# Will this change to a Trainium2 kernel pass its check?

The kernel runs 3 model parts in a row (ditl, santa, persimmon) on the 8 cores of one Trainium2 chip. It is written with Tile and Bass and kept as a source tree under src/, which a build step joins into one file. The check builds it, runs it in the instruction-level simulator with the race detector on, and compares the outputs with a reference. The source before the change passes.

## The change

~~~diff
--- a/src/ditl/ffn.py
+++ b/src/ditl/ffn.py
@@ -32,19 +32,24 @@
     nc, a, c, work = env.nc, env.arena, env.consts, env.santa.work
     fold.weights(env, env.santa)
     with section(env, "a_down", 1) as s:
+        banks = [a.bank((0, 1, 5)[i])[:, 0 : cols.stop - cols.start] for i, cols in enumerate(out.PARTS)]
+        def product(i, k):
+            w = env.stream.get(f"a_down{k // 4}")
+            return nc.tensor.matmul(banks[i], hidden(m)[k // 8][:, k % 8, :], w[:, k % 4, out.PARTS[i]], start=False, stop=k == 31)
         for i, cols in enumerate(out.PARTS):
-            bank = a.bank(i)[:, 0 : cols.stop - cols.start]
-            bias.start(nc, bank, c.ones, m.brow, 1, cols)
-            for k in range(32):
-                w = env.stream.get(f"a_down{k // 4}")
-                last = nc.tensor.matmul(bank, hidden(m)[k // 8][:, k % 8, :], w[:, k % 4, cols], start=False, stop=k == 31)
-                if cols is out.PARTS[-1] and k % 4 == 3:
-                    s.pe.up(last)
-                    s.free(s.pe, w)
-            if cols is not out.PARTS[-1]:
+            bias.start(nc, banks[i], c.ones, m.brow, 1, cols)
+        for k in range(24):
+            for i in range(3):
+                last = product(i, k)
+            if k % 4 == 3:
                 s.pe.up(last)
-            out.residual(env, m, s, m.y, m.x1, cols, bank, m.gate1)
+                s.free(s.pe, env.stream.get(f"a_down{k // 4}"))
+        for i, cols in enumerate(out.PARTS):
+            for k in range(24, 32):
+                last = product(i, k)
+            s.pe.up(last)
+            out.residual(env, m, s, m.y, m.x1, cols, banks[i], m.gate1)
             norm.stats(nc, s, m.y[:, cols], work, i)
-        s.free(s.pe, *hidden(m), m.brow, c.ones)
-        s.free(s.dve, m.tmp, m.x1, m.gate1, m.y, work, *a.banks(0, 2))
+        s.free(s.pe, *hidden(m), m.brow, c.ones, *(env.stream.get(f"a_down{j}") for j in (6, 7)))
+        s.free(s.dve, m.tmp, m.x1, m.gate1, m.y, work, *a.banks(0, 5))
 
--- a/src/ditl/layer.py
+++ b/src/ditl/layer.py
@@ -48,7 +48,9 @@
         weights.mod(env, 1)
         weights.out(env)
         weights.up(env, range(0, 8))
+        weights.down(env, (0,))
         attention.run(env, m)
+        weights.down(env, (1,))
         exchange.gather(cc, 3, m.z1[:], m.part1[:], "R i f -> S R (i f)")
         for g, mix in enumerate((m.mix0, m.mix1)):
             exchange.scatter(cc, 4, m.mixes[:, :, g, :], mix[:], "R p (S i) -> S p R i", wait=g == 1, acquire=m.mixes[:])
@@ -64,7 +66,6 @@
     warm.up(env, 4, 7)
     env.stream.hold()
     santa_weights.projections(env)
-    weights.down(env, range(0, 2))
     load_next(env)
     ffn.up(env, m)
     weights.down(env, range(2, 8))
--- a/src/ditl/weights.py
+++ b/src/ditl/weights.py
@@ -14,5 +14,5 @@
         part = (512 * j, 512 * j + 512)
         env.stream.load(f"a_up{j}", [128, 8, 512], lambda t, part=part: [(t[:], tiled(env.ins["ditl_w_up"], 0, 8, part))], slot=(10, 11, 0, 1, 2, 3, 4, 5)[j])
 def down(env, js):
-    rows(env, "down", (6, 7, 10, 11, 0, 1, 2, 3), js)
+    rows(env, "down", (7, 6, 10, 11, 0, 1, 2, 3), js)
 
--- a/src/santa/attention.py
+++ b/src/santa/attention.py
@@ -39,7 +39,7 @@
     def mix(self, i):
         nc, m, s, t = self.nc, self.m, self.s, ITEMS[i][0]
         bank = self.env.arena.bank(6 + i % 2)[:, 0:128]
-        nc.tensor.wait_ge(s.dve.sem, max(self.out[i], self.last[i - 2], self.rest.values if i == 0 else 0))
+        nc.tensor.wait_ge(s.dve.sem, max(self.out[i], self.last[i - 2], self.rest.values))
         if i == 1:
             nc.tensor.wait_ge(s.act.sem, self.rest.queries[0])
         for j in range(t + 1):
--- a/src/santa/layer.py
+++ b/src/santa/layer.py
@@ -15,13 +15,15 @@
     weights.out(env, range(4))
 def attention_half(env):
     tc, m, x = env.tc, env.santa, env.ditl.y
-    with tc.collective(replica_groups=ALL, shared_outs=[m.xs0[:], m.xs1[:], m.mixes[:]], sems=3) as cc:
+    with tc.collective(replica_groups=ALL, shared_outs=[m.xs0[:], m.xs1[:], m.kvs[:], m.mixes[:]], sems=4) as cc:
         warm.up(env, 2, 7)
         ln.first(env, m, x)
-        for slot, (g, xs) in enumerate(((1, m.xs1), (0, m.xs0))):
-            exchange.gather(cc, slot, xs[:], m.xt[:, g], "R p k i -> S p R k i")
+        exchange.gather(cc, 0, m.xs1[:], m.xt[:, 1], "R p k i -> S p R k i")
         env.pack_b.out(env.nc, m.cols[:], "b_q", "b_m")
         fold.bias_out(env, m)
+        qkv.keys_values(env, m)
+        exchange.gather(cc, 1, m.kvs[:], m.kv[:], "R p k t -> S p R k t")
+        exchange.gather(cc, 2, m.xs0[:], m.xt[:, 0], "R p k i -> S p R k i")
         env.stream.hold()
         weights.out(env, range(4, 8))
         weights.up(env, (0, 1))
@@ -30,12 +32,11 @@
         env.stream.hold()
         weights.up(env, (2, 3))
         persimmon_weights.keys(env)
-        warm.up(env, 14, 3)
+        warm.up(env, 12, 3)
         qkv.later(env, m)
-        qkv.keys(env, m)
         attention.run(env, m)
         for g, mix in ((1, m.mix1), (0, m.mix0)):
-            exchange.scatter(cc, 2, m.mixes[:, :, :, 64 * g : 64 * g + 48], mix[:], "R p h (S i) -> S p R h i", wait=g == 0, acquire=m.mixes[:])
+            exchange.scatter(cc, 3, m.mixes[:, :, :, 64 * g : 64 * g + 48], mix[:], "R p h (S i) -> S p R h i", wait=g == 0, acquire=m.mixes[:])
     warm.up(env, 16, 3)
     at = {name: env.pack_b.at[name][0] for name in env.pack_b.at}
     with tc.collective(replica_groups=ALL, shared_outs=[env.y0_all[:, :, :], m.h2s1[:]], sems=2) as cc:
--- a/src/santa/plan.py
+++ b/src/santa/plan.py
@@ -15,6 +15,8 @@
     "xt": ([128, 2, 8, 48], BF16, A + 40 * KB),
     "xs0": ([128, 8, 8, 48], BF16, A + 12 * KB),
     "xs1": ([128, 8, 8, 48], BF16, A + 18 * KB),
+    "kv": ([128, 2, 96], BF16, A + 42 * KB),
+    "kvs": ([128, 8, 2, 96], BF16, A + 64 * KB),
     "q": ([128, 2, 768], BF16, A + 28 * KB),
     "kt": ([128, 768], BF16, A + 31 * KB),
     "vt": ([128, 768], BF16, A + 32 * KB + 512),
@@ -26,8 +28,8 @@
     "nm": ([128, 12], F32, A + 52 * KB + 512),
     "sums": ([128, 12], F32, A + 52 * KB + 576),
     "rec": ([128, 12], F32, A + 52 * KB + 640),
-    "mix0": ([128, 2, 384], BF16, A + 64 * KB),
-    "mix1": ([128, 2, 384], BF16, A + 65 * KB + 512),
+    "mix0": ([128, 2, 384], BF16, A + 67 * KB),
+    "mix1": ([128, 2, 384], BF16, A + 68 * KB + 512),
     "x1": ([128, 2048], F32, A + 12 * KB),
     "xn2": ([128, 2048], BF16, A + 20 * KB),
     "h2": ([128, 2, 16, 48], BF16, A + 24 * KB),
--- a/src/santa/qkv.py
+++ b/src/santa/qkv.py
@@ -1,56 +1,61 @@
 from src.common.section import section
-from src.common.types import ACT, ADD, BF16, MUL
+from src.common.types import ACT, BF16
 from src.santa import config as cfg
-Q0, Q1, K, V = range(4)
-def project(env, m, s, g, i, b, eng, go=False):
-    nc, xs, bank, cols = env.nc, (m.xs0, m.xs1)[g], env.arena.bank(b)[:, 0:384], slice(384 * g, 384 * g + 384)
+def keys_values(env, m):
+    nc, a = env.nc, env.arena
+    with section(env, "b_kv", 1) as s:
+        for i in range(2):
+            ps = a.bank(4 + i)[:, 0:96]
+            for k in range(8):
+                last = nc.tensor.matmul(ps, m.wf[:, k, 256 + 128 * i : 384 + 128 * i], m.xt[:, :, k, :], start=k == 0, stop=k == 7)
+            n, bias = s.pe.up(last), m.bias[:, 2 + i : 3 + i]
+            (nc.vector, nc.scalar)[i].wait_ge(s.pe.sem, n)
+            if i == 0:
+                s.dve.up(nc.vector.tensor_scalar_add(m.kv[:, i, :], ps, bias))
+            else:
+                s.act.up(nc.scalar.activation(m.kv[:, i, :], ps, ACT.Identity, bias=bias))
+        s.free(s.pe, m.wf, m.xt)
+        s.free(s.dve, m.kv, m.bias, *a.banks(4))
+        s.free(s.act, m.kv, m.bias, *a.banks(5))
+def queries(env, m, s, g, h, b, go=False):
+    nc, xs, bank = env.nc, (m.xs0, m.xs1)[g], env.arena.bank(b)[:, 0:384]
     for k in range(8):
-        last = nc.tensor.matmul(bank, m.wf[:, k, 128 * i : 128 * i + 128], xs[:, :, k, :], start=k == 0, stop=k == 7)
+        last = nc.tensor.matmul(bank, m.wf[:, k, h * 128 : (h + 1) * 128], xs[:, :, k, :], start=k == 0, stop=k == 7)
         if go and k == 0:
             env.stream.go(nc.tensor)
-    out, scale, bias = (m.q[:, 0, cols], m.q[:, 1, cols], m.kt[:, cols], m.vt[:, cols])[i], cfg.SCALE if i < K else 1.0, m.bias[:, i : i + 1]
-    eng.wait_ge(s.pe.sem, s.pe.up(last))
-    if eng is nc.vector:
-        return s.dve.up(nc.vector.tensor_scalar(out=out, in0=bank, scalar1=scale, scalar2=bias, op0=MUL, op1=ADD))
-    return s.act.up(nc.scalar.activation(out, bank, ACT.Identity, bias=bias, scale=scale))
-def turn_values(env, m, s, g, count, n, bank):
-    nc = env.nc
-    nc.tensor.wait_ge(count.sem, n)
-    for t in range(3):
-        last = nc.tensor.transpose(bank[:, 128 * t : 128 * t + 128], m.vt[:, 384 * g + 128 * t : 384 * g + 128 * t + 128], env.consts.ident[:])
-    nc.vector.wait_ge(s.pe.sem, s.pe.up(last))
-    return s.dve.up(nc.vector.tensor_copy(m.v[:, 3 * g : 3 * g + 3, :], bank.rearrange("p (t f) -> p t f", t=3)))
+    nc.scalar.wait_ge(s.pe.sem, s.pe.up(last))
+    return s.act.up(nc.scalar.activation(m.q[:, h, g * 384 : (g + 1) * 384], bank, ACT.Identity, bias=m.bias[:, h : h + 1], scale=cfg.SCALE))
 def later(env, m):
-    nc, a, c = env.nc, env.arena, env.consts
-    with section(env, "b_qkv1") as s:
-        project(env, m, s, 1, K, 4, nc.scalar)
-        s.free(s.act, *a.banks(4))
-        n = project(env, m, s, 1, V, 5, nc.vector)
-        s.free(s.dve, *a.banks(5))
-        project(env, m, s, 1, Q0, 6, nc.scalar)
-        turn_values(env, m, s, 1, s.dve, n, a.bank(0).bitcast(BF16)[:, 0:384])
-        project(env, m, s, 1, Q1, 7, nc.vector)
-        s.free(s.pe, m.xs1, m.wf, m.vt, c.ident)
-        s.free(s.act, m.kt, m.q, m.bias, *a.banks(6))
-        s.free(s.dve, m.vt, m.v, m.q, m.bias, *a.banks(0, 7))
-def keys(env, m):
     nc, a = env.nc, env.arena
-    with section(env, "b_k0", 1) as s:
-        project(env, m, s, 0, K, 5, nc.scalar, go=True)
-        s.free(s.pe, m.xs0, m.wf)
-        s.free(s.act, m.kt, m.bias, *a.banks(5))
+    with section(env, "b_q1") as s:
+        for h in range(2):
+            queries(env, m, s, 1, h, 4 + h)
+            s.free(s.act, *a.banks(4 + h))
+        s.free(s.pe, m.xs1, m.wf)
+        s.free(s.act, m.q, m.bias)
+    with section(env, "b_order", 1) as s:
+        for g in range(2):
+            for i, (dst, copy, up) in enumerate(((m.kt, nc.scalar.copy, s.act), (m.vt, nc.vector.tensor_copy, s.dve))):
+                src = m.kvs[:, :, i, g * 48 : (g + 1) * 48]
+                up.up(copy(dst[:, g * 384 : (g + 1) * 384].rearrange("p (r i) -> p r i", r=8), src))
+        s.free(s.act, m.kt, m.kvs)
+        s.free(s.dve, m.vt, m.kvs)
 class Rest:
     def __init__(self, env, m, s):
-        self.env, self.m, self.s, self.bank, self.queries = env, m, s, env.arena.bank, [0, 0]
+        self.env, self.m, self.s, self.queries, self.values = env, m, s, [0, 0], 0
     def step(self, i):
-        env, m, s, act = self.env, self.m, self.s, self.env.nc.scalar
+        env, m, s, nc = self.env, self.m, self.s, self.env.nc
         if i == 1:
-            self.vt = project(env, m, s, 0, V, 6, act)
-        if i == 2:
-            self.values = turn_values(env, m, s, 0, s.act, self.vt, self.bank(6).bitcast(BF16)[:, 640:1024])
-            self.queries[0] = project(env, m, s, 0, Q0, 7, act)
+            ps = env.arena.bank(6).bitcast(BF16)[:, 0:768]
+            for t in range(6):
+                last = nc.tensor.transpose(ps[:, t * 128 : (t + 1) * 128], m.vt[:, t * 128 : (t + 1) * 128], env.consts.ident[:])
+            nc.vector.wait_ge(s.pe.sem, s.pe.up(last))
+            self.values = s.dve.up(nc.vector.tensor_copy(m.v[:], ps.rearrange("p (t f) -> p t f", t=6)))
+            s.free(s.pe, m.vt)
+        if i == 3:
+            self.queries[0] = queries(env, m, s, 0, 0, 7, go=True)
         if i == 4:
-            self.queries[1] = project(env, m, s, 0, Q1, 1, act)
-            s.free(s.pe, m.xs0, m.wf, m.vt)
-            s.free(s.act, m.vt, m.bias)
+            self.queries[1] = queries(env, m, s, 0, 1, 1)
+            s.free(s.pe, m.xs0, m.wf)
+            s.free(s.act, m.bias)
 
~~~

## Review

The change moves the santa key and value projection before the gather, adds tiles kv and kvs, and reorders the down weights and their banks. The first question is which tiles in src/santa/plan.py share the bytes of kv, kvs, mix0 and mix1.

~~~text
$ cat -n src/santa/plan.py | sed -n '1,70p'
1	from src.common.types import BF16, F32, KB
2	A = 4 * KB
3	T = A + 196 * KB
4	TABLE = {
5	    "wf": ([128, 8, 512], BF16, A + 44 * KB),
6	    "ga": ([128, 2, 2, 8], BF16, A + 58 * KB + 512),
7	    "ga32": ([128, 2, 2, 8], F32, A + 58 * KB + 576),
8	    "fold": ([128, 2, 256], F32, A + 59 * KB),
9	    "rows": ([44, 128], BF16, A + 96 * KB),
10	    "cols": ([128, 44], F32, T + 6688),
11	    "bias": ([128, 4], F32, T + 6880),
12	    "work": ([128, 64], F32, A + 8 * KB),
13	    "brow": ([128, 1024], BF16, A),
14	    "xn": ([128, 1024], BF16, A + 6 * KB),
15	    "xt": ([128, 2, 8, 48], BF16, A + 40 * KB),
16	    "xs0": ([128, 8, 8, 48], BF16, A + 12 * KB),
17	    "xs1": ([128, 8, 8, 48], BF16, A + 18 * KB),
18	    "q": ([128, 2, 768], BF16, A + 28 * KB),
19	    "kt": ([128, 768], BF16, A + 31 * KB),
20	    "vt": ([128, 768], BF16, A + 32 * KB + 512),
21	    "v": ([128, 6, 128], BF16, A + 34 * KB),
22	    "mixes": ([128, 8, 2, 128], BF16, A + 36 * KB),
23	    "p": ([128, 3, 768], BF16, A + 18 * KB),
24	    "pt": ([128, 2, 768], BF16, A + 24 * KB),
25	    "mixq": ([128, 2, 128], BF16, A + 52 * KB),
26	    "nm": ([128, 12], F32, A + 52 * KB + 512),
27	    "sums": ([128, 12], F32, A + 52 * KB + 576),
28	    "rec": ([128, 12], F32, A + 52 * KB + 640),
29	    "mix0": ([128, 2, 384], BF16, A + 64 * KB),
30	    "mix1": ([128, 2, 384], BF16, A + 65 * KB + 512),
31	    "x1": ([128, 2048], F32, A + 12 * KB),
32	    "xn2": ([128, 2048], BF16, A + 20 * KB),
33	    "h2": ([128, 2, 16, 48], BF16, A + 24 * KB),
34	    "h2s1": ([128, 8, 16, 48], BF16, A + 40 * KB),
35	    "h2s0": ([128, 8, 16, 48], BF16, A + 52 * KB),
36	    **{f"hid{g}{i}": ([128, 2, 384], BF16, A + (28 + 6 * g) * KB + 1536 * i) for g in range(2) for i in range(4)},
37	    "part0": ([128, 3, 512], BF16, A + 20 * KB),
38	    "part1": ([128, 3, 512], BF16, A + 23 * KB),
39	    "part2": ([128, 3, 512], BF16, A),
40	    **{f"z{i}": ([128, 3, 512], BF16, A + (64 + 3 * i) * KB) for i in range(4)},
41	    **{f"y{i}": ([128, 512], BF16, A + (4 + i) * KB) for i in range(4)},
42	}
~~~

The plan puts wf at A+44 KB, xt at A+40 KB, fold at A+59 KB, z0 at A+64 KB, and old mix0 and mix1 at A+64 and A+65.5 KB. Next question: in which order does src/santa/layer.py run its sections and collectives?

~~~text
$ cat -n src/santa/layer.py | sed -n '1,75p'
1	from src.common import exchange, warm
2	from src.common.types import ALL
3	from src.ditl import layer as ditl
4	from src.persimmon import layer as persimmon
5	from src.persimmon import weights as persimmon_weights
6	from src.santa import attention, ffn, fold, ln, out, plan, qkv, weights
7	def load(env):
8	    env.santa = env.arena.table("b", plan.TABLE)
9	    env.pack_b = fold.load(env, env.santa)
10	    env.nc.vector.memset(env.santa.mixes[:], 0.0)
11	def early(env):
12	    nc, m = env.nc, env.santa
13	    env.pack_b.turn(nc, env.arena.bank(3), env.consts.ident)
14	    fold.bias(env, m)
15	    weights.out(env, range(4))
16	def attention_half(env):
17	    tc, m, x = env.tc, env.santa, env.ditl.y
18	    with tc.collective(replica_groups=ALL, shared_outs=[m.xs0[:], m.xs1[:], m.mixes[:]], sems=3) as cc:
19	        warm.up(env, 2, 7)
20	        ln.first(env, m, x)
21	        for slot, (g, xs) in enumerate(((1, m.xs1), (0, m.xs0))):
22	            exchange.gather(cc, slot, xs[:], m.xt[:, g], "R p k i -> S p R k i")
23	        env.pack_b.out(env.nc, m.cols[:], "b_q", "b_m")
24	        fold.bias_out(env, m)
25	        env.stream.hold()
26	        weights.out(env, range(4, 8))
27	        weights.up(env, (0, 1))
28	        out.load(env, m)
29	        persimmon.load(env)
30	        env.stream.hold()
31	        weights.up(env, (2, 3))
32	        persimmon_weights.keys(env)
33	        warm.up(env, 14, 3)
34	        qkv.later(env, m)
35	        qkv.keys(env, m)
36	        attention.run(env, m)
37	        for g, mix in ((1, m.mix1), (0, m.mix0)):
38	            exchange.scatter(cc, 2, m.mixes[:, :, :, 64 * g : 64 * g + 48], mix[:], "R p h (S i) -> S p R h i", wait=g == 0, acquire=m.mixes[:])
39	    warm.up(env, 16, 3)
40	    at = {name: env.pack_b.at[name][0] for name in env.pack_b.at}
41	    with tc.collective(replica_groups=ALL, shared_outs=[env.y0_all[:, :, :], m.h2s1[:]], sems=2) as cc:
42	        ditl.finish(env, cc, 1)
43	        out.run(env, m, x, (at["g_m"], at["b_m"]))
44	        exchange.gather(cc, 0, m.h2s1[:], m.h2[:, 1], "R p k i -> S p R k i")
45	    env.b_up = at["b_up"]
46	    persimmon.coefficients(env)
47	    persimmon.turn_keys(env)
48	    out.add_bias(env, m)
49	    warm.up(env, 4, 3)
50	def down(env, cc, slot, g, nb):
51	    m = env.santa
52	    part = ffn.down(env, m, g, nb)
53	    exchange.scatter(cc, slot, getattr(m, f"z{nb}")[:], part[:], "R (S i) t f -> S (R i) t f", i=16)
54	def add_up(env, cc, slot, g, nb, which):
55	    m, dst = env.santa, env.y1[g][nb]
56	    y = ffn.add_up(env, m, g, nb, which, env.persimmon.work if g else None)
57	    exchange.to_core_0(env, cc, slot, [dst[r] for r in range(8)], y, dst)
58	def store(env, g, nb):
59	    cols = slice(nb * 512, (nb + 1) * 512)
60	    with exchange.on_core_0(env):
61	        env.nc.sync.dma_start(out=env.outs[1][384 * g : 384 * g + 384, cols].rearrange("(r i) f -> r i f", i=48), in_=env.y1[g][nb])
62	def block_1(env):
63	    tc, m, stream = env.tc, env.santa, env.stream
64	    stream.hold()
65	    weights.down(env)
66	    landing = [m.h2s0[:], m.z0[:], m.z1[:], m.z2[:], m.z3[:], env.y1[1][0:2]]
67	    with tc.collective(replica_groups=ALL, shared_outs=landing, sems=7) as cc:
68	        for part in range(4):
69	            ffn.up(env, m, 1, part, env.b_up, hold_pool=part == 0)
70	            stream.pause()
71	            if part == 0:
72	                exchange.gather(cc, 6, m.h2s0[:], m.h2[:, 0], "R p k i -> S p R k i")
73	        ditl.store(env, (0,))
74	        for nb in range(4):
75	            down(env, cc, nb, 1, nb)
~~~

The santa plan gives the byte offsets of the santa tiles and no stream slot. Which files and lines define or use the stream, its slots and its hold and go calls?

~~~text
$ grep -rnE 'stream\.(hold|go|load|get)|class Stream|slot=|def slot|def hold|def go' src
src/ditl/layer.py:47:        env.stream.hold()
src/ditl/layer.py:65:    env.stream.hold()
src/ditl/mod.py:20:    nc, c, n, w = env.nc, env.consts, TILES[part], env.stream.get(f"a_mod{part}")
src/ditl/weights.py:4:    env.stream.load(f"a_mod{part}", [128, cols.stop - cols.start], lambda t: [(t[:], env.ins["ditl_w_mod"][:, cols])], slot=(0, 6)[part])
src/ditl/weights.py:7:        env.stream.load(f"a_{name}{j}", [128, 4, 1024], lambda t, j=j: [(t[:], tiled(env.ins[f"ditl_w_{name}"], 4 * j, 4))], slot=slots[j])
src/ditl/weights.py:9:    env.stream.load("a_qkv", [128, 3, 8, 128], lambda t: [(t[:, i], env.ins[f"ditl_w_{n}"].rearrange("(p k) c -> p k c", k=8)) for i, n in enumerate("qkv")], slot=2)
src/ditl/weights.py:15:        env.stream.load(f"a_up{j}", [128, 8, 512], lambda t, part=part: [(t[:], tiled(env.ins["ditl_w_up"], 0, 8, part))], slot=(10, 11, 0, 1, 2, 3, 4, 5)[j])
src/ditl/ffn.py:13:            ps, w, hid = a.bank(4 + j % 4), env.stream.get(f"a_up{j}"), hidden(m)[j // 2]
src/ditl/ffn.py:39:                w = env.stream.get(f"a_down{k // 4}")
src/ditl/qkv.py:15:    nc, a, c, w = env.nc, env.arena, env.consts, env.stream.get("a_qkv")
src/ditl/qkv.py:51:                self.env.stream.go(nc.tensor)
src/ditl/out.py:16:    ws = [env.stream.get(f"a_o{j}") for j in range(2)]
src/ditl/out.py:25:                env.stream.go(nc.tensor)
src/common/stream.py:6:class Stream:
src/common/stream.py:12:    def hold(self):
src/common/stream.py:20:    def go(self, engine):
src/santa/layer.py:25:        env.stream.hold()
src/santa/layer.py:30:        env.stream.hold()
src/santa/layer.py:64:    stream.hold()
src/santa/fold.py:14:    nc, wkv, wq = env.nc, env.stream.get("b_kv"), env.stream.get("b_q")
src/santa/fold.py:28:    nc, wkv, wq, ps = env.nc, env.stream.get("b_kv"), env.stream.get("b_q"), env.arena.bank(6)
src/santa/weights.py:3:    ins, load, shape = env.ins, env.stream.load, dict(p=128, k=8)
src/santa/weights.py:4:    load("b_kv", [128, 2, 2, 8, 128], lambda t: [(t[:, i], ins[n].rearrange("(h p k) c -> p h k c", **shape)) for i, n in enumerate(("santa_w_k", "santa_w_v"))], slot=8)
src/santa/weights.py:5:    load("b_q", [128, 2, 8, 256], lambda t: [(t[:], ins["santa_w_q"].rearrange("(h p k) c -> p h k c", **shape))], slot=9)
src/santa/weights.py:8:        env.stream.load(f"b_o{j}", [128, 2, 2048], lambda t, j=j: [(t[:], tiled(env.ins["santa_w_o"], 2 * j, 2))], slot=4 + j)
src/santa/weights.py:11:        env.stream.load(f"b_up{j}", [128, 4, 1024], lambda t, j=j: [(t[:], tiled(env.ins["santa_w_up"], 4 * j, 4))], slot=j)
src/santa/weights.py:14:        env.stream.load(f"b_down{j}", [128, 2, 2048], lambda t, j=j: [(t[:], tiled(env.ins["santa_w_down"], 2 * j, 2))], slot=4 + j)
src/santa/ffn.py:7:    ws = [env.stream.get(f"b_up{j}") for j in range(4)]
src/santa/ffn.py:20:                env.stream.go(nc.tensor)
src/santa/ffn.py:24:        env.stream.go(nc.tensor)
src/santa/ffn.py:30:    ws = [env.stream.get(f"b_down{j}") for j in range(4)]
src/santa/ffn.py:40:        env.stream.go(nc.tensor)
src/santa/ffn.py:52:            env.stream.go(nc.tensor)
src/santa/qkv.py:10:            env.stream.go(nc.tensor)
src/santa/out.py:15:    ws = [env.stream.get(f"b_o{j}") for j in range(8)]
src/santa/out.py:23:                    env.stream.go(nc.tensor)
src/persimmon/proj.py:6:    wq, wk, wv = (env.stream.get(f"c_w{n}") for n in "qkv")
src/persimmon/values.py:18:            v = env.stream.get(f"c_v{g // 8}")
src/persimmon/weights.py:4:        env.stream.load(f"c_k{j}", [128, 8, 512], lambda t, j=j: [(t[:], w[:, 8 * j : 8 * j + 8, :])], slot=12 + j)
src/persimmon/weights.py:8:        env.stream.load(f"c_v{j}", [128, 8, 512], lambda t, j=j: [(t[:], w[:, 8 * j : 8 * j + 8, :])], slot=8 + j)
(45 lines in all)
~~~

The read of src/santa/layer.py showed the order of the santa half, with two holds before qkv.later; the grep pointed to src/common/stream.py. How do hold, go and a slot's load work, and on which engine and semaphore?

~~~text
$ cat -n src/common/stream.py | sed -n '1,75p'
1	from src.common.types import BF16, KB
2	SLOT = 8 * KB
3	SLOTS = 12
4	RING = 104 * KB
5	CACHE = 80 * KB
6	class Stream:
7	    def __init__(self, env):
8	        self.env, self.loads = env, {}
9	        self.sems = [env.tc.alloc_semaphore(f"slot{i}") for i in range(SLOTS + 3)]
10	        self.gate, self.held, self.opened, self.passed = env.tc.alloc_semaphore("gate"), 0, 0, 0
11	        self.paused = env.tc.alloc_semaphore("paused")
12	    def hold(self):
13	        self.held += 1
14	    def pause(self):
15	        self.held += 1
16	        self.passed = self.held
17	        with self.env.tc.tile_critical(name="pause", done={(self.paused, 1): []}):
18	            self.env.nc.sync.wait_ge(self.gate, self.held)
19	            self.env.nc.sync.nop().then_inc(self.paused, 1)
20	    def go(self, engine):
21	        self.opened += 1
22	        engine.nop().then_inc(self.gate, 1)
23	    def load(self, name, shape, srcs, slot):
24	        at = RING + slot * SLOT if slot < SLOTS else CACHE + (slot - SLOTS) * SLOT
25	        t = self.env.arena.place(f"w_{name}", shape, BF16, at)
26	        parts, done, sem = srcs(t), {}, self.sems[slot]
27	        with self.env.tc.tile_critical(name=f"load_{name}", done=done):
28	            if self.passed < self.held:
29	                self.passed = self.held
30	                self.env.nc.sync.wait_ge(self.gate, self.held)
31	            for view, src in parts:
32	                self.env.nc.sync.dma_start(out=view, in_=src).then_inc(sem, 16)
33	            done[(sem, 16 * len(parts))] = [t[:]]
34	        self.loads[name] = t
35	        return t
36	    def get(self, name):
37	        return self.loads[name]
~~~

The stream places each slot below 12 at 104 KB plus 8 KB times its number, so slot 6 is at 152 KB and slot 7 at 160 KB. The change alters the wait in mix of src/santa/attention.py. What order do the tensor, vector and scalar engines follow in that file, and who calls Rest.step and when?

~~~text
$ cat -n src/santa/attention.py | sed -n '1,80p'
1	from src.common.section import section
2	from src.common.types import ACT, AX, BF16, MAX
3	from src.santa import qkv
4	ITEMS = [(t, h) for t in (5, 4, 3, 2, 1, 0) for h in (0, 1)]
5	N = len(ITEMS)
6	class Attention:
7	    def __init__(self, env, m, s):
8	        self.env, self.m, self.s, self.nc, self.c = env, m, s, env.nc, env.consts
9	        zero = [0] * (N + 5)
10	        self.maxed, self.weighed, self.turned, self.out, self.mixed, self.normed, self.back, self.last = (list(zero) for _ in range(8))
11	        self.rest = qkv.Rest(env, m, s)
12	    def scores(self, i):
13	        nc, m, s, c, (t, h) = self.nc, self.m, self.s, self.c, ITEMS[i]
14	        pair, n = self.env.arena.bank(2 * (i % 2), 2), (t + 1) * 128
15	        q = m.q[:, h, t * 128 : (t + 1) * 128]
16	        nc.tensor.wait_ge(s.act.sem, max(self.weighed[i - 2], self.rest.queries[h] if t < 3 else 0))
17	        for lo in range(0, n, 512):
18	            hi, bank = min(lo + 512, n), pair[:, lo // 512, :]
19	            last = nc.tensor.matmul(bank[:, : hi - lo], q, m.kt[:, lo:hi], start=True, stop=hi < n)
20	        last = nc.tensor.matmul(bank[:, n - 128 - lo : n - lo], c.ident[:], c.causal_t[:], start=False, stop=True)
21	        nc.vector.wait_ge(s.pe.sem, s.pe.up(last))
22	        flat = pair.rearrange("p b f -> p (b f)")[:, :n]
23	        self.maxed[i] = s.dve.up(nc.vector.tensor_reduce(out=m.nm[:, i : i + 1], in_=flat, axis=AX, op=MAX, negate=True))
24	        nc.scalar.wait_ge(s.dve.sem, self.maxed[i])
25	        nc.scalar.wait_ge(s.pe.sem, self.turned[i - 3])
26	        self.weighed[i] = s.act.up(nc.scalar.activation(m.p[:, i % 3, :n], flat, ACT.Exp, bias=m.nm[:, i : i + 1], accum_out=m.sums[:, i : i + 1]))
27	    def turn(self, i):
28	        nc, m, s, c, n = self.nc, self.m, self.s, self.c, (ITEMS[i][0] + 1) * 128
29	        bank = self.env.arena.bank(4 + i % 2).bitcast(BF16)
30	        nc.tensor.wait_ge(s.act.sem, self.weighed[i])
31	        nc.tensor.wait_ge(s.dve.sem, self.out[i - 2])
32	        for j in range(0, n, 128):
33	            last = nc.tensor.transpose(bank[:, j : j + 128], m.p[:, i % 3, j : j + 128], c.ident[:])
34	        self.turned[i] = s.pe.up(last)
35	        nc.vector.wait_ge(s.act.sem, self.weighed[i])
36	        s.dve.up(nc.vector.reciprocal(m.rec[:, i : i + 1], m.sums[:, i : i + 1]))
37	        nc.vector.wait_ge(s.pe.sem, self.turned[i])
38	        self.out[i] = s.dve.up(nc.vector.tensor_copy(m.pt[:, i % 2, :n], bank[:, :n]))
39	    def mix(self, i):
40	        nc, m, s, t = self.nc, self.m, self.s, ITEMS[i][0]
41	        bank = self.env.arena.bank(6 + i % 2)[:, 0:128]
42	        nc.tensor.wait_ge(s.dve.sem, max(self.out[i], self.last[i - 2], self.rest.values if i == 0 else 0))
43	        if i == 1:
44	            nc.tensor.wait_ge(s.act.sem, self.rest.queries[0])
45	        for j in range(t + 1):
46	            last = nc.tensor.matmul(bank, m.pt[:, i % 2, j * 128 : (j + 1) * 128], m.v[:, j, :], start=j == 0, stop=j == t)
47	        self.mixed[i] = s.pe.up(last)
48	        nc.scalar.wait_ge(s.pe.sem, self.mixed[i])
49	        nc.scalar.wait_ge(s.dve.sem, self.out[i])
50	        self.normed[i] = s.act.up(nc.scalar.activation(m.mixq[:, i % 2, :], bank, ACT.Copy, scale=m.rec[:, i : i + 1]))
51	    def finish(self, i):
52	        nc, m, s, c, (t, h) = self.nc, self.m, self.s, self.c, ITEMS[i]
53	        bank = self.env.arena.bank(6 + i % 2).bitcast(BF16)[:, 512:640]
54	        nc.tensor.wait_ge(s.act.sem, self.normed[i])
55	        self.back[i] = s.pe.up(nc.tensor.transpose(bank, m.mixq[:, i % 2, :], c.ident[:]))
56	        nc.vector.wait_ge(s.pe.sem, self.back[i])
57	        mix = (m.mix0, m.mix1)[t // 3]
58	        self.last[i] = s.dve.up(nc.vector.tensor_copy(mix[:, h, (t % 3) * 128 : (t % 3 + 1) * 128], bank))
59	        if i in (5, 11):
60	            s.free(s.dve, mix)
61	def run(env, m):
62	    c = env.consts
63	    with section(env, "b_attention") as s:
64	        a = Attention(env, m, s)
65	        for i in range(N + 4):
66	            for step, at in ((a.scores, i), (a.turn, i - 2), (a.mix, i - 3), (a.finish, i - 4)):
67	                if 0 <= at < N:
68	                    step(at)
69	            a.rest.step(i)
70	        banks = env.arena.banks
71	        s.free(s.pe, m.q, m.kt, m.v, m.p, m.pt, m.mixq, c.ident, c.causal_t)
72	        s.free(s.dve, m.v, m.sums, m.rec, m.pt, *banks(6, 7))
73	        s.free(s.dve, *banks(4, 5), at=a.out[N - 1])
74	        s.free(s.act, m.q, *banks(0, 2), at=a.weighed[N - 1])
75	        s.free(s.act, m.p, m.nm, m.sums, m.rec, m.mixq)
~~~

The first stream load traced after a hold makes the sync engine wait for the gate. Hazards so far: a_down1 in slot 6 over a_mod1, slot 7 bytes, banks 0, 1, 5 in ffn, xs0 order against the gate, kv and kvs bytes. When does src/ditl/mod.py read a_mod1?

~~~text
$ cat -n src/ditl/mod.py | sed -n '1,75p'
1	from src.common.section import section
2	from src.common.types import ACT, ADD, MUL
3	from src.ditl import config as cfg
4	TILES = (16, 32)
5	def load(env, m):
6	    env.nc.scalar.dma_start(out=m.cond[:], in_=env.ins["ditl_cond"][:, :])
7	def load_first(env, m):
8	    env.nc.sync.dma_start(out=m.bm1[:], in_=env.ins["ditl_b_mod"][0:2048].rearrange("(h p k) -> p h k", p=128, k=8))
9	def load_gates(env, m):
10	    for g, first in enumerate((cfg.GATE1, cfg.GATE2)):
11	        env.nc.sync.dma_start(out=m.bgate[:, g, :], in_=env.ins["ditl_b_mod"][first : first + 1024].unsqueeze(0))
12	def silu(env, m):
13	    nc, c, ps = env.nc, env.consts, env.arena.bank(1)[:, 0:1]
14	    nc.scalar.activation(m.th[:], m.cond[:], ACT.Tanh, scale=0.5)
15	    nc.vector.tensor_scalar(out=m.th[:], in0=m.th[:], scalar1=1.0, scalar2=0.5, op0=ADD, op1=MUL)
16	    nc.vector.tensor_tensor(out=m.srow[:], in0=m.th[:], in1=m.cond[:], op=MUL)
17	    nc.tensor.matmul(ps, m.srow[:], c.ones[0:1, 0:1], start=True, stop=True)
18	    nc.vector.tensor_copy(m.sc[:], ps)
19	def partial(env, m, s, part, ps, t):
20	    nc, c, n, w = env.nc, env.consts, TILES[part], env.stream.get(f"a_mod{part}")
21	    rows = (m.part0, m.part1)[part]
22	    for i in range(n):
23	        last = nc.tensor.matmul(ps[:, i : i + 1], w[:, i * 128 : (i + 1) * 128], m.sc[:], start=True, stop=True)
24	    nc.vector.wait_ge(s.pe.sem, s.pe.up(last))
25	    nc.tensor.wait_ge(s.dve.sem, s.dve.up(nc.vector.tensor_copy(m.own[:, 0:n], ps[:, 0:n])))
26	    k = s.pe.up(nc.tensor.transpose(t[0:n], m.own[:, 0:n], c.ident32[:]))
27	    s.free(s.pe, w, m.sc, m.own, c.ident32)
28	    yield
29	    nc.vector.wait_ge(s.pe.sem, k)
30	    s.dve.up(nc.vector.tensor_copy(rows[:], t[0:n]))
31	    s.free(s.dve, m.own, rows)
32	def first_columns(env, m, s, ps):
33	    nc, c = env.nc, env.consts
34	    for h in range(2):
35	        for k in range(8):
36	            last = nc.tensor.matmul(ps[:, 8 * h + k : 8 * h + k + 1], m.z0[:, 1024 * h + k : 1024 * h + 1024 : 8], c.ones[0:8, 0:1], start=True, stop=True)
37	    nc.vector.wait_ge(s.pe.sem, s.pe.up(last))
38	    s.dve.up(nc.vector.tensor_tensor(out=m.sh[:], in0=ps[:, 0:8], in1=m.bm1[:, 0], op=ADD))
39	    s.dve.up(nc.vector.scalar_tensor_tensor(out=m.cols[:, 0:8], in0=ps[:, 8:16], scalar=1.0, in1=m.bm1[:, 1], op0=ADD, op1=ADD))
40	def columns(env, m, which):
41	    nc, c, n, z = env.nc, env.consts, TILES[1], m.z1
42	    ps, first = env.arena.bank(0), 16
43	    with section(env, "a_columns1", which) as s:
44	        for i in range(n):
45	            last = nc.tensor.matmul(ps[:, i : i + 1], z[:, i * 128 : (i + 1) * 128], c.ones[0:8, 0:1], start=True, stop=True)
46	        nc.vector.wait_ge(s.pe.sem, s.pe.up(last))
47	        k = s.dve.up(nc.vector.tensor_tensor(out=m.cols[:, first : first + n], in0=ps[:, 0:n], in1=m.bmod[:, first : first + n], op=ADD))
48	        nc.vector.wait_ge(s.dve.sem, k)
49	        scale = m.cols[:, cfg.C_SCALE2 : cfg.C_SCALE2 + 8]
50	        s.dve.up(nc.vector.tensor_scalar_add(scale, scale, 1.0))
51	        s.free(s.pe, z, c.ones, *env.arena.banks(0))
52	        s.free(s.dve, m.cols, m.bmod, *env.arena.banks(0))
53	def gate(env, m, g, which):
54	    nc, c, a, first = env.nc, env.consts, env.arena, (cfg.GATE1, cfg.GATE2)[g] - 2048
55	    out = (m.gate0, m.gate1)[g]
56	    with section(env, f"a_gate{g}", which) as s:
57	        for half in range(2):
58	            bank, cols = a.bank(4 + half), slice(first + half * 512, first + half * 512 + 512)
59	            nc.tensor.matmul(bank, c.ones[0:8, :], m.z1[:, cols], start=True, stop=False)
60	            n = s.pe.up(nc.tensor.matmul(bank, c.ones[0:1, :], m.bgate[:, g, half * 512 : (half + 1) * 512], start=False, stop=True))
61	            nc.scalar.wait_ge(s.pe.sem, n)
62	            s.act.up(nc.scalar.copy(out[:, half * 512 : (half + 1) * 512], bank))
63	        s.free(s.pe, m.z1, m.bgate, c.ones, *a.banks(4, 5))
64	        s.free(s.act, out, *a.banks(4, 5))
~~~

The partial step frees a_mod1 at mod.py line 27 on the tensor engine, and TILES gives part 1 as 32 columns of 128, so slot 6 holds 8 KB. Which other lines place memory, and who emits layer steps?

~~~text
$ grep -rnE '\.place\(|\.table\(|slots|(rows|tiled)\(env|alloc_|early\(|load_next|half\(|block_1' src
src/ditl/layer.py:8:    runs = tokens.own_rows(env.ins["ditl_x"], env.pid)
src/ditl/layer.py:24:def attention_half(env):
src/ditl/layer.py:26:    m = env.ditl = env.arena.table("a", plan.TABLE)
src/ditl/layer.py:45:        attention.early(env, m)
src/ditl/layer.py:58:def feed_forward_half(env, load_next):
src/ditl/layer.py:68:    load_next(env)
src/ditl/layer.py:79:        for p, n, rows in (tokens.all_rows(env.outs[0])[i] for i in parts):
src/ditl/attention.py:51:def half(env, m, s, g):
src/ditl/attention.py:61:def early(env, m):
src/ditl/attention.py:63:        half(env, m, s, 0)
src/ditl/attention.py:69:        read = half(env, m, s, 1)
src/ditl/weights.py:5:def rows(env, name, slots, js=None):
src/ditl/weights.py:6:    for j in js if js is not None else range(len(slots)):
src/ditl/weights.py:7:        env.stream.load(f"a_{name}{j}", [128, 4, 1024], lambda t, j=j: [(t[:], tiled(env.ins[f"ditl_w_{name}"], 4 * j, 4))], slot=slots[j])
src/ditl/weights.py:11:    rows(env, "o", (8, 9))
src/ditl/weights.py:15:        env.stream.load(f"a_up{j}", [128, 8, 512], lambda t, part=part: [(t[:], tiled(env.ins["ditl_w_up"], 0, 8, part))], slot=(10, 11, 0, 1, 2, 3, 4, 5)[j])
src/ditl/weights.py:17:    rows(env, "down", (6, 7, 10, 11, 0, 1, 2, 3), js)
src/schedule.py:5:    ditl.attention_half(env)
src/schedule.py:6:    ditl.feed_forward_half(env, santa.load)
src/schedule.py:7:    santa.early(env)
src/schedule.py:8:    santa.attention_half(env)
src/schedule.py:9:    santa.block_1(env)
src/common/arena.py:10:        pairs = [nc.alloc_psum_tensor(f"pair{i}", [P, 2, BANK], F32) for i in range(2)]
src/common/arena.py:11:        self.psum = [pairs[0], pairs[0], pairs[1], pairs[1], *(nc.alloc_psum_tensor(f"bank{i}", [P, 1, BANK], F32) for i in range(4, 8))]
src/common/arena.py:17:        return self.nc.alloc_sbuf_tensor_at(name, list(shape), dtype, offset=self.base + at)
src/common/arena.py:21:            setattr(out, name, self.place(f"{layer}_{name}", shape, dtype, at))
src/common/stream.py:9:        self.sems = [env.tc.alloc_semaphore(f"slot{i}") for i in range(SLOTS + 3)]
src/common/stream.py:10:        self.gate, self.held, self.opened, self.passed = env.tc.alloc_semaphore("gate"), 0, 0, 0
src/common/stream.py:11:        self.paused = env.tc.alloc_semaphore("paused")
src/common/stream.py:25:        t = self.env.arena.place(f"w_{name}", shape, BF16, at)
src/common/consts.py:23:    nc, c = env.nc, env.arena.table("const", TABLE)
src/common/env.py:6:        self.sems = [[tc.alloc_semaphore(f"{e}{i}") for e in ENGINES] for i in range(2)]
src/santa/layer.py:8:    env.santa = env.arena.table("b", plan.TABLE)
src/santa/layer.py:11:def early(env):
src/santa/layer.py:16:def attention_half(env):
src/santa/layer.py:62:def block_1(env):
src/santa/weights.py:8:        env.stream.load(f"b_o{j}", [128, 2, 2048], lambda t, j=j: [(t[:], tiled(env.ins["santa_w_o"], 2 * j, 2))], slot=4 + j)
src/santa/weights.py:11:        env.stream.load(f"b_up{j}", [128, 4, 1024], lambda t, j=j: [(t[:], tiled(env.ins["santa_w_up"], 4 * j, 4))], slot=j)
src/santa/weights.py:14:        env.stream.load(f"b_down{j}", [128, 2, 2048], lambda t, j=j: [(t[:], tiled(env.ins["santa_w_down"], 2 * j, 2))], slot=4 + j)
src/persimmon/layer.py:5:    m = env.persimmon = env.arena.table("c", plan.TABLE)
(44 lines in all)
~~~

The change takes bank 5 with banks 0 and 1 in src/ditl/ffn.py. Which banks does ffn.up hold, and what did down free before?

~~~text
$ cat -n src/ditl/ffn.py | sed -n '1,55p'
1	from src.common import bias, norm
2	from src.common.section import section
3	from src.common.types import ACT
4	from src.ditl import out
5	from src.santa import fold
6	def hidden(m):
7	    return [getattr(m, f"hid{i}") for i in range(4)]
8	def up(env, m):
9	    nc, a = env.nc, env.arena
10	    with section(env, "a_up") as s:
11	        freed = []
12	        for j in range(8):
13	            ps, w, hid = a.bank(4 + j % 4), env.stream.get(f"a_up{j}"), hidden(m)[j // 2]
14	            if j >= 4:
15	                nc.tensor.wait_ge(s.act.sem, freed[j - 4])
16	            for i in range(4):
17	                for k in range(8):
18	                    last = nc.tensor.matmul(ps[:, i * 128 : (i + 1) * 128], w[:, k, i * 128 : (i + 1) * 128], m.h2[:, k, :], start=k == 0, stop=k == 7)
19	            nc.scalar.wait_ge(s.pe.sem, s.pe.up(last))
20	            s.free(s.pe, w)
21	            for i in range(4):
22	                n = 4 * j + i
23	                s.act.up(nc.scalar.activation(hid[:, n % 8, :], ps[:, i * 128 : (i + 1) * 128], ACT.Gelu_apprx_tanh, bias=m.bmod[:, 48 + n : 49 + n]))
24	            freed.append(s.act.n)
25	            if j >= 4:
26	                s.free(s.act, *a.banks(4 + j % 4))
27	            if j % 2:
28	                s.free(s.act, hid)
29	        s.free(s.pe, m.h2)
30	        s.free(s.act, m.bmod)
31	def down(env, m):
32	    nc, a, c, work = env.nc, env.arena, env.consts, env.santa.work
33	    fold.weights(env, env.santa)
34	    with section(env, "a_down", 1) as s:
35	        for i, cols in enumerate(out.PARTS):
36	            bank = a.bank(i)[:, 0 : cols.stop - cols.start]
37	            bias.start(nc, bank, c.ones, m.brow, 1, cols)
38	            for k in range(32):
39	                w = env.stream.get(f"a_down{k // 4}")
40	                last = nc.tensor.matmul(bank, hidden(m)[k // 8][:, k % 8, :], w[:, k % 4, cols], start=False, stop=k == 31)
41	                if cols is out.PARTS[-1] and k % 4 == 3:
42	                    s.pe.up(last)
43	                    s.free(s.pe, w)
44	            if cols is not out.PARTS[-1]:
45	                s.pe.up(last)
46	            out.residual(env, m, s, m.y, m.x1, cols, bank, m.gate1)
47	            norm.stats(nc, s, m.y[:, cols], work, i)
48	        s.free(s.pe, *hidden(m), m.brow, c.ones)
49	        s.free(s.dve, m.tmp, m.x1, m.gate1, m.y, work, *a.banks(0, 2))
~~~

The changed down interleaves three accumulations. Which tensors do a.bank(5) and a.banks(0, 5) name in src/common/arena.py, and does a free of bank 0 cover its pair?

~~~text
$ cat -n src/common/arena.py | sed -n '1,40p'
1	from src.common.types import F32, KB, P
2	SLAB = 207 * KB
3	BANK = 512
4	class Arena:
5	    def __init__(self, nc, stack):
6	        self.nc = nc
7	        self.base = -(-nc.sbuf_base // 32) * 32
8	        self.slab = stack.enter_context(nc.sbuf_tensor("slab", [P, SLAB // 4], F32))
9	        assert nc.sbuf_base == self.base + SLAB
10	        pairs = [nc.alloc_psum_tensor(f"pair{i}", [P, 2, BANK], F32) for i in range(2)]
11	        self.psum = [pairs[0], pairs[0], pairs[1], pairs[1], *(nc.alloc_psum_tensor(f"bank{i}", [P, 1, BANK], F32) for i in range(4, 8))]
12	    def place(self, name, shape, dtype, at):
13	        size = 4 if dtype == F32 else 2
14	        for d in shape[1:]:
15	            size *= d
16	        assert at % 32 == 0 and at + size <= SLAB, (name, at, size)
17	        return self.nc.alloc_sbuf_tensor_at(name, list(shape), dtype, offset=self.base + at)
18	    def table(self, layer, rows):
19	        out = Table()
20	        for name, (shape, dtype, at) in rows.items():
21	            setattr(out, name, self.place(f"{layer}_{name}", shape, dtype, at))
22	        return out
23	    def bank(self, i, n=1):
24	        return self.psum[i][:, :, :] if n == 2 else self.psum[i][:, i % 2 if i < 4 else 0, :]
25	    def banks(self, *which):
26	        return list({id(self.psum[i]): self.psum[i] for i in which}.values())
27	class Table:
28	    pass
~~~

Bank 5 is its own tensor, while banks 0 and 1 are one pair. A slot 6 load for a_down1 stands after attention.run, so the a_mod1 read must have come before it. Where does src/ditl/attention.py run mod.partial for part 1 and which banks and engines does it use?

~~~text
$ cat -n src/ditl/attention.py | sed -n '45,100p'
45	        for i in range(4):
46	            last = nc.tensor.transpose(t[:, i * 128 : (i + 1) * 128], m.mixq[:, 4 * g + i, :], c.ident[:])
47	        nc.scalar.wait_ge(s.pe.sem, s.pe.up(last))
48	        s.act.up(nc.scalar.copy(mix[:], t))
49	        s.free(s.act, mix)
50	    return Unit([score(i) for i in range(4)], [maxima(i) for i in range(4)], turn, shift, [key(j) for j in range(8)], weigh, norm, after if h else None)
51	def half(env, m, s, g):
52	    nc, read = env.nc, []
53	    for p in range(2):
54	        pair = env.arena.bank(2 * p, 2)
55	        for b in range(2):
56	            q = m.q[:, 0, 0].rearrange("p r i -> p (r i)")[:, (2 * p + b) * 128 : (2 * p + b + 1) * 128]
57	            last = nc.tensor.matmul(pair[:, b, :], q, m.k[:, 0, g].rearrange("p r i -> p (r i)"), start=True, stop=True)
58	        nc.vector.wait_ge(s.pe.sem, s.pe.up(last))
59	        read.append(s.dve.up(nc.vector.tensor_reduce(out=m.mx[:, g, 2 * p : 2 * p + 2], in_=pair, axis=AX, op=MAX, negate=True)))
60	    return read
61	def early(env, m):
62	    with section(env, "a_early", 1) as s:
63	        half(env, m, s, 0)
64	        s.free(s.pe, m.q, m.k, *env.arena.banks(0, 2))
65	        s.free(s.dve, m.mx, *env.arena.banks(0, 2))
66	def run(env, m):
67	    nc, c = env.nc, env.consts
68	    def first(s):
69	        read = half(env, m, s, 1)
70	        qkv.last(env, m, s)
71	        nc.vector.wait_ge(s.dve.sem, read[1])
72	        return read, s.dve.up(nc.vector.tensor_tensor(out=m.mw[:, 0, 64:68], in0=m.mx[:, 0], in1=m.mx[:, 1], op=MIN))
73	    with section(env, "a_attention", 1) as s:
74	        ps, late = env.arena.bank(7), []
75	        early = {
76	            (0, 2): lambda: late.append(mod.partial(env, m, s, 1, ps[:, 264:296], ps[:, 296:424])) or next(late[0]),
77	            (0, 4): lambda: next(late[0], None),
78	        }
79	        p = Pipeline(env, s, cfg.SCALE)
80	        p.run([unit(env, m, g, h) for g in range(2) for h in range(2)], first, early, lambda: [warm.one(env, 0) for _ in range(3)])
81	        s.free(s.pe, m.q, m.k, m.v, m.pt, m.mw, m.mixq, c.ident, c.ones, c.blocks, *env.arena.banks(*range(8)))
82	        s.free(s.dve, m.q, m.mw, m.mx, m.rec, m.mixq, c.blocks, *env.arena.banks(6, 7))
83	        s.free(s.dve, *env.arena.banks(0, 2), at=max(p.read))
84	        s.free(s.act, m.pt, *env.arena.banks(4, 5), at=max(p.freed))
85	        s.free(s.act, *env.arena.banks(6, 7))
~~~

The down change leans on PARTS, on residual and on bank order. How many parts are there in src/ditl/out.py, what count does residual wait for, and when do the go calls come?

~~~text
$ cat -n src/ditl/out.py | sed -n '1,65p'
1	from src.common import bias, norm, warm
2	from src.common.section import section
3	from src.common.types import ADD, MUL
4	from src.ditl import ln
5	PARTS = (slice(0, 512), slice(512, 768), slice(768, 1024))
6	def residual(env, m, s, out, x, cols, bank, gate):
7	    nc = env.nc
8	    nc.vector.wait_ge(s.pe.sem, s.pe.n)
9	    n = s.dve.up(nc.vector.tensor_tensor(out=m.tmp[:, cols], in0=bank, in1=gate[:, cols], op=MUL))
10	    nc.vector.wait_ge(s.dve.sem, n)
11	    n = s.dve.up(nc.vector.tensor_tensor(out=out[:, cols], in0=m.tmp[:, cols], in1=x[:, cols], op=ADD))
12	    nc.vector.wait_ge(s.dve.sem, n)
13	    return n
14	def run(env, m):
15	    nc, a, c = env.nc, env.arena, env.consts
16	    ws = [env.stream.get(f"a_o{j}") for j in range(2)]
17	    with section(env, "a_out", 1) as s:
18	        for i, cols in enumerate(PARTS):
19	            bank = a.bank((0, 1, 6)[i])[:, 0 : cols.stop - cols.start]
20	            bias.start(nc, bank, c.ones, m.brow, 0, cols)
21	            for r in range(8):
22	                last = nc.tensor.matmul(bank, m.mixes[:, r].rearrange("p g i -> p (g i)"), ws[r // 4][:, r % 4, cols], start=False, stop=r == 7)
23	            s.pe.up(last)
24	            if i == 0:
25	                env.stream.go(nc.tensor)
26	            residual(env, m, s, m.x1, m.x, cols, bank, m.gate0)
27	            norm.stats(nc, s, m.x1[:, cols], m.work, i)
28	        s.free(s.pe, *ws, m.mixes, m.brow, c.ones)
29	        s.free(s.dve, m.tmp, m.x, m.x1, m.gate0, m.work, *a.banks(0, 6))
30	def norm_second(env, m):
31	    c, a = env.consts, env.arena
32	    with section(env, "a_ln2", 1) as s:
33	        ln.second(env, m, s, warm.pace(env, 7))
34	        s.free(s.pe, m.xn, c.ident, c.ones, c.blocks, *a.banks(2, 7))
35	        s.free(s.dve, m.x1, m.xn, m.work, m.cols, m.h2, *a.banks(2))
36	        s.free(s.act, m.h2, m.cols, *a.banks(2, 3))
37	        s.free(s.pool, m.work, c.minus_half)
~~~

PARTS has 3 slices. The persimmon table is placed by persimmon.load, which the changed src/santa/layer.py calls after the gather into kvs and before the attention that writes santa's mix tiles. Do the lines of src/persimmon/plan.py place tiles over kvs, kv or the mixes?

~~~text
$ cat -n src/persimmon/plan.py | sed -n '1,60p'
1	from src.common.types import BF16, F32, KB
2	A = 4 * KB
3	T = A + 196 * KB
4	TABLE = {
5	    "xn": ([128, 2048], BF16, A + 34 * KB),
6	    "h": ([128, 16, 48], BF16, A + 38 * KB),
7	    "hs": ([128, 16, 48], BF16, A + 40 * KB),
8	    "t": ([128, 768], F32, A),
9	    "qkv": ([48, 2, 4, 64], F32, A),
10	    "qd": ([48, 4, 2, 64], BF16, A + 3 * KB),
11	    "v": ([48, 4, 64], BF16, A + 39 * KB + 512),
12	    "rot": ([48, 2, 4, 64], F32, A + 26 * KB),
13	    "t2": ([48, 2, 4, 64], F32, A + 10 * KB),
14	    "sel": ([128, 192, 8], F32, A + 40 * KB),
15	    "px": ([128, 24, 9, 8], BF16, A + 46 * KB),
16	    "rec": ([128, 192], F32, A + 50 * KB),
17	    "u": ([128, 192], BF16, A + 51 * KB),
18	    "vp": ([64, 192], F32, A + 34 * KB),
19	    "mixes": ([128, 8, 2, 48], BF16, A + 36 * KB + 512),
20	    "ys": ([48, 8, 256], BF16, A),
21	    "bias": ([48, 3, 256], BF16, T),
22	    "base": ([48, 256], F32, T + 1536),
23	    "xr": ([48, 256], BF16, T + 2560),
24	    "bo": ([48, 256], BF16, T + 3072),
25	    "y": ([48, 256], BF16, T + 2560),
26	    "qm": ([128, 24, 2, 8], BF16, T + 4096),
27	    "s9": ([128, 24, 9], F32, T + 4864),
28	    "p9": ([128, 24, 9], BF16, T + 5728),
29	    "e9": ([128, 24, 9], F32, A + 34 * KB + 768),
30	    "small": ([128, 4, 32], F32, A + 35 * KB + 608),
31	    "mix": ([128, 2, 48], BF16, A + 9 * KB + 256),
32	    "gb": ([128, 2, 16], BF16, A + 9 * KB + 448),
33	    "gains": ([48, 2, 64], BF16, A + 9 * KB + 512),
34	    "angle": ([48, 2, 16], BF16, A + 9 * KB + 768),
35	    "cf": ([48, 2, 64], F32, T + 3584),
36	    "sf": ([48, 2, 32], F32, A + 8 * KB + 512),
37	    "work": ([128, 32], F32, A + 8 * KB + 768),
38	    "ss": ([48, 24], F32, A + 9 * KB),
39	    "newc": ([48, 2, 4, 16], F32, T + 6176),
40	}
~~~

The persimmon table leaves kvs free. By memory, counts and queues no hazard fires; the scheduler's own order was not shown. What does the check report?

## Verdict

1. The change computes key and value before the gather (kv, kvs), moves the xs0 gather last, interleaves down's products in banks 0, 1, 5 and loads a_down0 and a_down1 earlier.
2. Memory: kv at A+42 KB follows xt (1536 bytes at A+40 KB) and precedes wf at A+44 KB. kvs takes 3072 bytes at A+64 KB, ending where mix0 begins at A+67 KB. The persimmon table places nothing at A+64 to A+70 KB.
3. a_down1 takes slot 6 after a_mod1; mod.py line 27 frees a_mod1 inside ditl attention.run, before the new load. Slot 7 has no earlier load in weights.py.
4. Banks: a_up frees bank 5 on the scalar engine; a_down frees banks 0 and 5 on the vector engine, and bank 0 covers its pair. residual waits for s.pe.n after each part's up.
5. Rest: the transposes use bank 6 in step 1, mix 0 comes in iteration 3 and waits for rest.values. Query 0 uses bank 7 in step 3, and mix 1 waits for its scalar count.
6. Gate: the third go moves into b_attention. The sync loads behind it feed later phases; likely none feeds attention.
7. Weightiest is a cycle through the gate or slot 6; the lines read show none. Tile's own scheduling order stays open, weighed as unlikely to fail.

Forecast: passes.

## The check

~~~text
tile_stack_ditl_santa_persimmon.py: 50 modules, 1864 lines
Relative error of output 0 in the simulator: 2.409e-03
Relative error of output 1 in the simulator: 4.773e-03
Relative error of output 2 in the simulator: 5.057e-03
1 passed
~~~

## What the pass rests on

The check passed, with relative errors of 2.409e-03, 4.773e-03 and 5.057e-03. The slot order 7, 6 keeps the early a_down0 load away from a_mod1, which ditl attention still reads. With slots 6 and 7 in the former order, does the read of a_mod1 find its own bytes?

The load of a_down0 is now traced before ditl attention.run, while mod.partial reads a_mod1 inside that section. With a_down0 back in slot 6, its load is traced after the a_mod1 load, and the read comes later in the trace. The tensor engine should then read bytes that belong to a_down0 at src/ditl/mod.py line 23. That should be a bad read, without any missing order for the race detector.

~~~diff
--- a/src/ditl/weights.py
+++ b/src/ditl/weights.py
@@ -14,5 +14,5 @@
         part = (512 * j, 512 * j + 512)
         env.stream.load(f"a_up{j}", [128, 8, 512], lambda t, part=part: [(t[:], tiled(env.ins["ditl_w_up"], 0, 8, part))], slot=(10, 11, 0, 1, 2, 3, 4, 5)[j])
 def down(env, js):
-    rows(env, "down", (7, 6, 10, 11, 0, 1, 2, 3), js)
+    rows(env, "down", (6, 7, 10, 11, 0, 1, 2, 3), js)
 
~~~

Bad read: the build should succeed, then the simulator should stop at src/ditl/mod.py line 23, in the matmul that reads a_mod1, because those bytes were last written through a_down0.

~~~text
tile_stack_ditl_santa_persimmon.py: 50 modules, 1864 lines
E   concourse.bass_interp.WorkerFailure: Worker process crashed during simulation: 1 (exit code 1), 2 (exit code 1), 3 (exit code 1), 4 (exit code 1), 5 (exit code 1), 6 (exit code 1), 7 (exit code 1), 8 (exit code 1)
E   Worker 1 raised RuntimeError: Attempt to read data for sbuf tensor timed_kernel/w_a_mod1_576 (id: 72) accessed memory that's potentially conflicting with
E     - timed_kernel/w_a_down0_632 (debug: Some(OpDebugInfo(OpDebugInfoData { op_name: None, tensorizer_id: None, filename: Some("tile_stack_ditl_santa_persimmon.py"), lineno: Some(36), bass_funcname: Some("common_arena__Arena.place"), kernel_name: Some("test_tile_stack_ditl_santa_persimmon:timed_kernel"), 
E    [len(self.mem_ids) = 205]
E   caused by RuntimeError: in instruction I-701: OpDebugInfo(OpDebugInfoData { op_name: None, tensorizer_id: None, filename: Some("tile_stack_ditl_santa_persimmon.py"), lineno: Some(376), bass_funcname: Some("ditl_mod__partial"), kernel_name: Some("test_tile_stack_ditl_santa_persimmon:timed_kernel"), 
E   (The other workers' errors are in this exception's `raised`, and on stderr.)
1 failed
~~~

## Why

In src/ditl/weights.py the changed kernel puts a_down0 in slot 7 and a_down1 in slot 6. src/ditl/layer.py traces a_down0's load before attention.run and a_down1's after it, and mod.partial reads a_mod1 from slot 6 inside that call. That version passed. With the former slot order restored and nothing else altered, a_down0 landed in slot 6, all eight workers crashed, and worker 1 reported in mod.partial that its read of a_mod1 potentially conflicts with a_down0. The runs do not isolate the other parts, such as kvs, the later xs0 gather or the banks in a_down.

In both passing versions the slot 6 load that replaces a_mod1 was traced after the attention call that reads a_mod1; in the failing one it was traced before.

Read before the verdict: src/santa/plan.py:1-70, src/santa/layer.py:1-75, src/common/stream.py:1-75, src/santa/attention.py:1-80, src/ditl/mod.py:1-75, src/ditl/ffn.py:1-55, src/common/arena.py:1-40, src/ditl/attention.py:45-100, src/ditl/out.py:1-65, src/persimmon/plan.py:1-60.
